# Will this change to a Trainium2 kernel pass its check?

The kernel runs 3 model parts in a row (gptneo, yuan, nllbd) on the 8 cores of one Trainium2 chip. It is written with Tile and Bass and kept as a source tree under src/, which a build step joins into one file. The check builds it, runs it in the instruction-level simulator with the race detector on, and compares the outputs with a reference. The source before the change passes.

## The change

~~~diff
--- a/src/common/vectors.py
+++ b/src/common/vectors.py
@@ -3,6 +3,7 @@
          "nllbd_g_c": (64, 8), "nllbd_b_c": (72, 8), "nllbd_g_m": (80, 8), "nllbd_b_m": (88, 8)}
 BIASES = {"gptneo_b_up": (0, 8), "nllbd_b_up": (8, 4), "nllbd_b_q": (12, 1), "nllbd_b_k": (13, 1), "nllbd_b_v": (14, 1),
           "nllbd_b_cq": (15, 1), "nllbd_b_ck": (16, 1), "nllbd_b_cv": (17, 1)}
+ROWS = {v: at - 8 for v, (at, _) in BIASES.items() if at >= 8}
 EARLY = ("gptneo_g_m", "gptneo_b_m", "gptneo_b_up")
 EARLY_GAINS, EARLY_BIASES = 32, 8
 def place(arena):
--- a/src/nllbd/claim.py
+++ b/src/nllbd/claim.py
@@ -1,4 +1,4 @@
-ON_DVE = ("n_stat", "n_xn", "n_h", "n_q", "n_p", "n_pt", "n_mt", "n_hid", "n_part", "n_ys", "n_out0", "n_out1")
+ON_DVE = ("n_stat", "n_xn", "n_h", "n_q", "n_p", "n_pt", "n_mt", "n_hid", "n_part", "n_ys", "n_out0", "n_out1", "n_t", "n_qkv")
 ON_ACT = ("n_e", "n_xn", "n_h", "n_hid", "n_part")
 def run(k):
     for n in ON_DVE:
--- a/src/nllbd/config.py
+++ b/src/nllbd/config.py
@@ -6,9 +6,9 @@
 TURN_BANKS = (2, 3)
 MEM_BANKS = (4, 5, 6)
 CK_BANK, CV_BANK = 7, 4
-QKV_BANKS = (4, 5, 6)
+PRODUCT_BANK = 6
 SELF_BANK, SELF_TURN, SELF_MIX = 7, 2, 3
-CQ_BANK, CROSS_BANKS, CROSS_TURN, CROSS_MIX = 6, (4, 5), (2, 3), 7
+CROSS_BANKS, CROSS_TURN, CROSS_MIX = (4, 5), (2, 3), 7
 ON_DVE = 5
 WARM_BANK = 7
 UP_BANKS, DOWN_BANKS, SUM_BANK = (4, 5), (6, 7), 4
--- a/src/nllbd/cross.py
+++ b/src/nllbd/cross.py
@@ -1,19 +1,15 @@
-from src.common import soft, warm
-from src.nllbd import mixing
-from src.nllbd.config import CQ_BANK, CROSS_BANKS, CROSS_MIX, CROSS_TURN, MEM_TILES, TILES
-from src.nllbd.self_in import query
-def run(k, tiles, landed):
-    nc, pe, h = k.nc, k.pe, k.sb("n_h")
-    out = k.bank(CQ_BANK)[:, 0:128]
-    pe.wait(landed)
-    for t in range(TILES):
-        pe.wait(tiles[t])
-        m = nc.tensor.matmul(out=out, lhsT=k.sb("n_wcq")[:, t, :], rhs=h[:, t, :], start=t == 0, stop=t == TILES - 1)
-    q = query(k, out, "nllbd_b_cq", pe.mark(m))
-    pe.wait(q)
+from src.common import evac, soft, turn, warm
+from src.nllbd import mixing, raw
+from src.nllbd.config import CROSS_BANKS, CROSS_MIX, CROSS_TURN, MEM_TILES, PRODUCT_BANK, TURN_BANKS
+def run(k, tiles, minus, root):
+    nc, pe, rows = k.nc, k.pe, k.sb("n_qkv")
+    out = k.bank(PRODUCT_BANK)[:, 0:128]
+    pe.wait(raw.applied(k, rows[:, 0:128], out, 384, 128, raw.products(k, tiles, ("cq",), out, None), minus, root))
+    q = turn.blocks(k, TURN_BANKS[0], [rows[:, 0:128]])
+    pe.wait(evac.copy(k, k.dve, k.sb("n_q")[:], k.half(TURN_BANKS[0])[:, 0:128], q))
     s = [k.bank(b)[:, 0:384] for b in CROSS_BANKS]
     ready = [pe.mark(nc.tensor.matmul(out=s[i], lhsT=k.sb("n_q")[:], rhs=k.sb("n_ck")[:, i, :], start=True, stop=True)) for i in range(2)]
-    warm.run(k, CQ_BANK, 10)
+    warm.run(k, PRODUCT_BANK, 10)
     e, p, cv = k.sb("n_e"), k.sb("n_p"), k.sb("n_cv")
     ready = soft.rows(k, s, [e[:, i, :] for i in range(2)], [p[:, i, :] for i in range(2)], k.sb("n_stat")[:, 24:28], ready)
     groups = [([p[:, i, a * 128:a * 128 + 128] for a in range(MEM_TILES)], [cv[:, a, i, :] for a in range(MEM_TILES)]) for i in range(2)]
--- a/src/nllbd/loads.py
+++ b/src/nllbd/loads.py
@@ -13,17 +13,18 @@
 def memory(k, after):
     k.sp.wait(*after)
     _whole(k, "n_mem", "mem", MEM_TILES)
-    _tiled(k, ("ck", "cv"))
+    _tiled(k, ("q", "k", "v", "ck", "cv"))
 def self_weights(k, after):
-    qkv = _tiled(k, ("q", "k", "v"), after)
+    k.sp.wait(*after)
     line = _line(k, "n_bo", "o")
     _whole(k, "n_wo", "w_o", TILES)
-    return qkv, line
+    _tiled(k, ("cq",))
+    return line
 def cross_weights(k, after):
-    q, = _tiled(k, ("cq",), after)
+    k.sp.wait(*after)
     line = _line(k, "n_bco", "co")
     _whole(k, "n_wco", "w_co", TILES)
-    return q, line
+    return line
 def mlp_weights(k, after):
     up = k.stream.load("n_up", k.ins["nllbd_w_up"].rearrange("(p k) n -> p k n", k=TILES), after=after)
     return up, _whole(k, "n_down", "w_down", HIDDEN)
--- a/src/nllbd/memory.py
+++ b/src/nllbd/memory.py
@@ -1,7 +1,7 @@
 from src.common import evac, turn
 from src.common.vectors import bias
 from src.common.kinds import FN, OP
-from src.nllbd.config import CK_BANK, CV_BANK, MEM_BANKS, MEM_TILES, TILES
+from src.nllbd.config import CK_BANK, CV_BANK, MEM_BANKS, MEM_TILES, SCALE, TILES
 def turned(k):
     mem, memt, points = k.sb("n_mem"), k.sb("n_memt"), []
     for a in range(MEM_TILES):
@@ -22,9 +22,10 @@
     p = k.pe.mark(m)
     ck, b = k.sb("n_ck"), bias(k, "nllbd_b_ck")
     k.dve.wait(p)
-    k.dve.mark(nc.vector.tensor_scalar(out=ck[0:64, 0, :], in0=out[0:64], scalar1=b[0:64], scalar2=None, op0=OP.add))
+    k.dve.mark(nc.vector.tensor_scalar(out=ck[0:64, 0, :], in0=out[0:64], scalar1=b[0:64], scalar2=SCALE, op0=OP.add, op1=OP.mult))
     k.act.wait(p)
-    k.act.mark(nc.scalar.activation(out=ck[64:128, 1, :], in_=out[64:128], func=FN.Identity, bias=b[64:128], scale=1.0))
+    k.act.wait(k.act.mark(nc.scalar.mul(out=k.sb("n_bck")[64:128], in_=b[64:128], mul=SCALE)))
+    k.act.mark(nc.scalar.activation(out=ck[64:128, 1, :], in_=out[64:128], func=FN.Identity, bias=k.sb("n_bck")[64:128], scale=SCALE))
     out = k.bank(CV_BANK)[:, 0:384].rearrange("p (a f) -> p a f", a=MEM_TILES)
     for a in range(MEM_TILES):
         for t in range(TILES):
--- a/src/nllbd/plan.py
+++ b/src/nllbd/plan.py
@@ -7,6 +7,7 @@
                ("n_kp", [128, 2, 128], BF), ("n_vp", [128, 2, 128], BF))
     arena.plan("flow", 0, ("n_xn", [128, 1024], BF), ("n_h", [128, 8, 128], BF), ("n_q", [128, 128], BF), ("n_e", [128, 2, 384], F32), ("n_p", [128, 2, 384], BF),
                ("n_pt", [128, 6, 128], BF), ("n_mt", [128, 128], BF), ("n_hid", [128, 4, 128], BF), ("n_part", [128, 8, 128], BF), ("n_ys", [128, 128], BF),
-               ("n_out0", [128, 512], BF), ("n_out1", [128, 512], BF), ("n_y1", [128, 2048], BF), ("n_stat", [128, 32], F32))
+               ("n_out0", [128, 512], BF), ("n_out1", [128, 512], BF), ("n_y1", [128, 2048], BF), ("n_stat", [128, 32], F32), ("n_shift", [128, 16], F32),
+               ("n_gw", [128, 512], F32), ("n_bw", [128, 512], F32), ("n_t", [128, 384], F32), ("n_qkv", [128, 384], BF), ("n_bck", [128, 1], F32))
     arena.plan("mail", 16 * KB, ("mixa", [128, 8, 128], BF), ("mixc", [128, 8, 128], BF), ("parts1", [128, 8, 128], BF), ("y2", [128, 8, 128], BF))
 
--- /dev/null
+++ b/src/nllbd/raw.py
@@ -0,0 +1,64 @@
+from src.common import evac, norm, turn, warm
+from src.common.consts import EPS
+from src.common.kinds import FN, OP
+from src.common.vectors import GAINS, ROWS, gain
+from src.nllbd.config import TILES, TURN_BANKS, WARM_BANK
+from src.nllbd.residual import banks
+HALF = TILES // 2
+def constants(k, which, names, at, bank):
+    nc, pe, n = k.nc, k.pe, 128 * len(names)
+    out = k.bank(bank)
+    for dest, vector in (("n_gw", "nllbd_g_" + which), ("n_bw", "nllbd_b_" + which)):
+        col, _ = GAINS[vector]
+        for j, name in enumerate(names):
+            w, part = k.sb("n_w" + name), out[:, j * 128:j * 128 + 128]
+            for t in range(TILES):
+                v = k.sb("gains_b")[:, col + t:col + t + 1].broadcast_to([128, 128])
+                m = nc.tensor.matmul(out=part, lhsT=v, rhs=w[:, t, :], start=j == t == 0, stop=False, skip_group_check=True)
+            if dest == "n_bw" and name != "v":
+                row = ROWS["nllbd_b_" + name]
+                pick = k.sb("ident")[0:10, row:row + 1].broadcast_to([10, 128])
+                m = nc.tensor.matmul(out=part, lhsT=pick, rhs=k.sb("bias_rows1")[:], start=False, stop=False, skip_group_check=True)
+        p = evac.copy(k, k.dve, k.sb(dest)[:, at:at + n], out[:, 0:n], pe.mark(m))
+        pe.wait(p)
+def shift_by(k, rows, ready):
+    nc, dve, stat = k.nc, k.dve, k.sb("n_shift")
+    for i, piece in enumerate(rows):
+        dve.wait(ready)
+        p = dve.mark(nc.vector.bn_stats(out=stat[:, 4 + 6 * i:10 + 6 * i], in_=piece))
+    dve.wait(p)
+    dve.wait(dve.mark(nc.vector.bn_aggr(out=stat[:, 0:2], in_=stat[:, 4:4 + 6 * len(rows)])))
+    return dve.mark(nc.vector.tensor_scalar(out=stat[:, 2:3], in0=stat[:, 0:1], scalar1=-1.0, scalar2=None, op0=OP.mult))
+def turned(k, which, ready, shifted, warmth):
+    nc, act, dve = k.nc, k.act, k.dve
+    x, xb, h, stat, shift = banks(k), k.sb("n_xn"), k.sb("n_h"), k.sb("n_stat"), k.sb("n_shift")
+    halves = [xb[:, 0:512], xb[:, 512:1024]]
+    dve.wait(ready[0], shifted)
+    first = dve.mark(nc.vector.tensor_scalar(out=halves[0], in0=x[0], scalar1=shift[:, 0:1], scalar2=None, op0=OP.subtract))
+    act.wait(ready[1], shifted)
+    second = act.mark(nc.scalar.activation(out=halves[1], in_=x[1], func=FN.Identity, bias=shift[:, 2:3], scale=1.0))
+    warm.run(k, WARM_BANK, warmth)
+    k.pe.wait(first, second)
+    low = turn.blocks(k, TURN_BANKS[0], [xb[:, t::TILES] for t in range(HALF)])
+    high = turn.blocks(k, TURN_BANKS[1], [xb[:, t::TILES] for t in range(HALF, TILES)])
+    p = norm.moments(k, halves, stat, [first, second])
+    dve.wait(p)
+    minus = dve.mark(nc.vector.tensor_scalar(out=stat[:, 3:4], in0=stat[:, 0:1], scalar1=-1.0, scalar2=None, op0=OP.mult))
+    g = gain(k, "nllbd_g_" + which)
+    tiles = turn.scaled_dve(k, TURN_BANKS[0], h, g[:, 0:HALF], None, low) + turn.scaled_act(k, TURN_BANKS[1], h[:, HALF:TILES, :], g[:, HALF:TILES], None, high)
+    return tiles, minus, norm.inverse_root(k, stat[:, 2:3], stat[:, 1:2], EPS["nllbd"], p)
+def products(k, tiles, names, out, landed):
+    for j, name in enumerate(names):
+        k.pe.wait(landed)
+        for t in range(TILES):
+            k.pe.wait(tiles[t])
+            m = k.nc.tensor.matmul(out=out[:, j * 128:j * 128 + 128], lhsT=k.sb("n_h")[:, t, :], rhs=k.sb("n_w" + name)[:, t, :],
+                                   start=j == t == 0, stop=t == TILES - 1, skip_group_check=True)
+    return k.pe.mark(m)
+def applied(k, out, product, at, n, ready, minus, root):
+    nc, dve, stat, t = k.nc, k.dve, k.sb("n_stat"), k.sb("n_t")[:, 0:n]
+    dve.wait(ready, minus)
+    p = dve.mark(nc.vector.scalar_tensor_tensor(out=t, in0=k.sb("n_gw")[:, at:at + n], scalar=stat[:, 3:4], in1=product, op0=OP.mult, op1=OP.add))
+    dve.wait(p, root)
+    return dve.mark(nc.vector.scalar_tensor_tensor(out=out, in0=t, scalar=stat[:, 2:3], in1=k.sb("n_bw")[:, at:at + n], op0=OP.mult, op1=OP.add))
+
--- a/src/nllbd/self_in.py
+++ b/src/nllbd/self_in.py
@@ -1,30 +1,23 @@
-from src.common.vectors import bias
+from src.common import evac, turn
 from src.common.kinds import FN, OP
-from src.nllbd.config import QKV_BANKS, SCALE, TILES
-def query(k, source, name, ready):
-    k.dve.wait(ready)
-    return k.dve.mark(k.nc.vector.tensor_scalar(out=k.sb("n_q")[:], in0=source, scalar1=bias(k, name), scalar2=SCALE, op0=OP.add, op1=OP.mult))
-def run(k, tiles, landed):
-    nc, pe, act, h = k.nc, k.pe, k.act, k.sb("n_h")
-    banks = [k.bank(b)[:, 0:128] for b in QKV_BANKS]
-    done = []
-    for i, n in enumerate("qkv"):
-        w = k.sb("n_w" + n)
-        pe.wait(landed[i])
-        for t in range(TILES):
-            pe.wait(tiles[t])
-            a, b = (h, w) if n == "v" else (w, h)
-            m = nc.tensor.matmul(out=banks[i], lhsT=a[:, t, :], rhs=b[:, t, :], start=t == 0, stop=t == TILES - 1)
-        done.append(pe.mark(m))
-    q = query(k, banks[0], "nllbd_b_q", done[0])
-    act.wait(done[1])
-    k.dve.wait(done[1])
-    b, kp = bias(k, "nllbd_b_k"), k.sb("n_kp")
-    kp = (act.mark(nc.scalar.activation(out=kp[0:64, 0, :], in_=banks[1][0:64], func=FN.Identity, bias=b[0:64], scale=1.0)),
-          k.dve.mark(nc.vector.tensor_scalar(out=kp[64:128, 1, :], in0=banks[1][64:128], scalar1=b[64:128], scalar2=None, op0=OP.add)))
-    k.dve.wait(done[2])
+from src.nllbd import raw
+from src.nllbd.config import PRODUCT_BANK, SCALE, TURN_BANKS
+NAMES = ("q", "k", "v")
+def run(k, tiles, minus, root):
+    nc, rows, kp, vp = k.nc, k.sb("n_qkv"), k.sb("n_kp"), k.sb("n_vp")
+    out = k.bank(PRODUCT_BANK)[:, 0:384]
+    p = raw.applied(k, rows[:], out, 0, 384, raw.products(k, tiles, NAMES, out, None), minus, root)
+    k.pe.wait(p)
+    q = turn.blocks(k, TURN_BANKS[0], [rows[:, 0:128]])
+    key = turn.blocks(k, TURN_BANKS[1], [rows[:, 128:256]])
+    source = k.half(TURN_BANKS[1])[:, 0:128]
+    k.act.wait(key)
+    k0 = k.act.mark(nc.scalar.activation(out=kp[0:64, 0, :], in_=source[0:64], func=FN.Copy, scale=SCALE))
+    q = evac.copy(k, k.dve, k.sb("n_q")[:], k.half(TURN_BANKS[0])[:, 0:128], q)
+    k.dve.wait(key)
+    k1 = k.dve.mark(nc.vector.tensor_scalar(out=kp[64:128, 1, :], in0=source[64:128], scalar1=SCALE, scalar2=None, op0=OP.mult))
+    k.pool.wait(p)
     for i in range(2):
-        own = slice(i * 64, i * 64 + 64)
-        vp = k.dve.mark(nc.vector.tensor_copy(out=k.sb("n_vp")[:, i, own], in_=banks[2][:, own]))
-    return q, kp, vp
+        v = k.pool.mark(nc.gpsimd.tensor_copy(out=vp[:, i, i * 64:i * 64 + 64], in_=rows[:, 256 + i * 64:320 + i * 64]))
+    return q, (k0, k1), v
 
--- a/src/nllbd/self_mix.py
+++ b/src/nllbd/self_mix.py
@@ -1,6 +1,6 @@
 from src.common import soft, warm
 from src.nllbd import mixing
-from src.nllbd.config import QKV_BANKS, SELF_BANK, SELF_MIX, SELF_TURN
+from src.nllbd.config import PRODUCT_BANK, SELF_BANK, SELF_MIX, SELF_TURN
 def mask(k):
     k.nc.tensor.matmul(out=k.bank(SELF_BANK)[:, 0:256], lhsT=k.sb("ident")[:], rhs=k.sb("mask")[:], start=True, stop=False)
 def run(k, q, kp, vp):
@@ -8,7 +8,7 @@
     k.pe.wait(q, *kp)
     m = k.nc.tensor.matmul(out=s, lhsT=k.sb("n_q")[:], rhs=k.sb("n_kp")[:].rearrange("p h r -> p (h r)"), start=False, stop=True)
     point = k.pe.mark(m)
-    warm.run(k, QKV_BANKS[0], 10)
+    warm.run(k, PRODUCT_BANK, 10)
     pr = [p[:, i, 0:128] for i in range(2)]
     ready = soft.rows(k, [s[:, i * 128:i * 128 + 128] for i in range(2)], [e[:, i, 0:128] for i in range(2)], pr, k.sb("n_stat")[:, 24:28], [point],
                       s.rearrange("p (h r) -> p h r", h=2))
--- a/src/schedule.py
+++ b/src/schedule.py
@@ -3,8 +3,8 @@
 from src.common.kernel import Kernel
 from src.gptneo import down, loads as g_loads, norm as g_norm, plan as g_plan, reduce, up
 from src.gptneo.config import TURN_BANKS
-from src.nllbd.config import CQ_BANK, UP_BANKS, WARM_BANK
-from src.nllbd import claim, cross, finish, loads as n_loads, memory, mlp, plan as n_plan, residual, rows, self_in, self_mix
+from src.nllbd.config import PRODUCT_BANK, UP_BANKS, WARM_BANK
+from src.nllbd import claim, cross, finish, loads as n_loads, memory, mlp, plan as n_plan, raw, residual, rows, self_in, self_mix
 from src.yuan import keys, loads as y_loads, norm as y_norm, out, plan as y_plan, project, rope, scores, soften, values
 from src.yuan.config import AHEAD, CHUNKS, EARLY
 def shards(cols, rows, vec):
@@ -74,26 +74,29 @@
     with k.stage("yuan_out"):
         claim.run(k)
         out.run(k)
+        residual.begin(k)
+        shifted = raw.shift_by(k, [k.sb("y0")[:, c * 512:c * 512 + 512] for c in range(2)], None)
+        raw.constants(k, "a", self_in.NAMES, 0, PRODUCT_BANK)
         memory_turned = memory.turned(k)
-        residual.begin(k)
-        memory.projected(k, memory_turned)
     x.gather(k.arena.peek("y1")[:], k.arena.peek("y_ys")[:])
     with k.stage("nllbd_self"):
         ready = residual.add_first(k)
-        qkv, line = n_loads.self_weights(k, ready[:1])
-        tiles = rows.normed(k, residual.banks(k), "a", ready, 26)
+        line = n_loads.self_weights(k, ready[:1])
         self_mix.mask(k)
-        self_mix.run(k, *self_in.run(k, tiles, qkv))
+        self_mix.run(k, *self_in.run(k, *raw.turned(k, "a", ready, shifted, 10)))
         residual.add_bias(k, "n_bo", line)
-        warm.run(k, WARM_BANK, 36)
     x.gather(k.arena.peek("mixa")[:], k.arena.peek("n_mt")[:])
+    with k.stage("nllbd_memory"):
+        memory.projected(k, memory_turned)
+        raw.constants(k, "c", ("cq",), 384, PRODUCT_BANK)
+        warm.run(k, WARM_BANK, 8)
     with k.stage("nllbd_cross"):
         come, ready = residual.add_projected(k, "mixa", "n_wo")
-        q, line = n_loads.cross_weights(k, (come,))
-        tiles = rows.normed(k, residual.banks(k), "c", ready)
-        cross.run(k, tiles, q)
+        line = n_loads.cross_weights(k, (come,))
+        shifted = raw.shift_by(k, residual.banks(k)[:1], ready[0])
+        cross.run(k, *raw.turned(k, "c", ready, shifted, 8))
         residual.add_bias(k, "n_bco", line)
-        warm.run(k, CQ_BANK, 24)
+        warm.run(k, PRODUCT_BANK, 24)
     nc.sync.dma_start(out=outs[0][:, :], in_=k.arena.peek("y0")[:])
     x.gather(k.arena.peek("mixc")[:], k.arena.peek("n_mt")[:])
     with k.stage("yuan_rows"):
~~~

## Review

The change moves the nllbd normalisation behind the products and adds tiles n_shift, n_gw, n_bw, n_t, n_qkv and n_bck. The diff also changes the stages of src/schedule.py. This read asks in which order plans, loads, stages and exchanges are issued in the first part.

~~~text
$ cat -n src/schedule.py | sed -n '1,80p'
1	from src.common import consts, vectors, warm
2	from src.common.exchange import Exchange
3	from src.common.kernel import Kernel
4	from src.gptneo import down, loads as g_loads, norm as g_norm, plan as g_plan, reduce, up
5	from src.gptneo.config import TURN_BANKS
6	from src.nllbd.config import CQ_BANK, UP_BANKS, WARM_BANK
7	from src.nllbd import claim, cross, finish, loads as n_loads, memory, mlp, plan as n_plan, residual, rows, self_in, self_mix
8	from src.yuan import keys, loads as y_loads, norm as y_norm, out, plan as y_plan, project, rope, scores, soften, values
9	from src.yuan.config import AHEAD, CHUNKS, EARLY
10	def shards(cols, rows, vec):
11	    heads = (None, cols[1], None, None)
12	    return {**g_loads.shards(cols, rows, vec), **y_loads.shards(cols, heads), **n_loads.shards(cols, rows, vec)}
13	def run(tc, ins, outs, stack):
14	    k = Kernel(tc, ins, outs, stack)
15	    nc = tc.nc
16	    consts.place(k.arena)
17	    vectors.place(k.arena)
18	    g_plan.place(k.arena)
19	    y_plan.place(k.arena)
20	    n_plan.place(k.arena)
21	    x = Exchange(k, stack, ["parts0", "y0", "mix", "y1", "mixa", "mixc", "parts1", "y2"], 8)
22	    with k.stage("gptneo"):
23	        landed = g_loads.inputs(k)
24	        ups, downs = g_loads.weights(k)
25	        small = vectors.load_early(k)
26	        ident = consts.make(k)
27	        late = vectors.load_late(k)
28	        k.table("exp")
29	        spread = vectors.spread_early(k, small, ident, TURN_BANKS[1])
30	        h = g_norm.run(k, landed, spread, ident)
31	        k.table("gelu")
32	        hid, up_read = up.run(k, h, ups)
33	        key_loads = [y_loads.cache(k, "k", c, (up_read,)) for c in range(AHEAD)]
34	        y_loads.weights(k)
35	        k.table("exp")
36	        vectors.spread_late(k, late, TURN_BANKS[0])
37	        down.run(k, hid, downs)
38	    x.swap_rows(k.arena.peek("parts0")[:], k.arena.peek("g_part")[:])
39	    free, turned = {}, []
40	    with k.stage("yuan_keys"):
41	        landed = key_loads + [y_loads.cache(k, "k", c, ()) for c in range(AHEAD, CHUNKS)]
42	        for c in range(EARLY):
43	            turned.append(keys.turn_chunk(k, c, landed[c], free))
44	    with k.stage("gptneo_sum"):
45	        reduce.run(k)
46	    x.gather_rows(k.arena.peek("y0")[:], k.arena.peek("g_ys")[:])
47	    with k.stage("yuan"):
48	        for c in range(EARLY, AHEAD):
49	            turned.append(keys.turn_chunk(k, c, landed[c], free))
50	        warm.run(k, WARM_BANK, 48)
51	        tiles, root = y_norm.run(k)
52	        qk, v, projected = project.run(k, tiles, root)
53	        turned.append(keys.turn_chunk(k, AHEAD, landed[AHEAD], free))
54	        qt, new = rope.run(k, qk)
55	        k.pool.wait(projected)
56	        memory.clear(k)
57	        emptied, kept = [], []
58	        for c in range(CHUNKS):
59	            if len(turned) < CHUNKS:
60	                turned.append(keys.turn_chunk(k, len(turned), landed[len(turned)], free))
61	            scored = scores.chunk(k, c, turned[c][0], qt, emptied, kept)
62	        landed = [y_loads.cache(k, "v", c, (turned[c][1],)) for c in range(CHUNKS)]
63	        normed, diag = soften.rows(k, kept[-1], new)
64	        weights = soften.columns(k, normed)
65	        values.begin(k, v, diag)
66	        for c in range(CHUNKS):
67	            mixed = values.chunk(k, c, landed[c], weights)
68	            if c % values.HALF == values.HALF - 1:
69	                values.finish(k, c // values.HALF, mixed)
70	        y_loads.out_weights(k, mixed)
71	        n_loads.memory(k, (projected, scored, kept[-1]))
72	        warm.run(k, WARM_BANK, 44)
73	    x.gather(k.arena.peek("mix")[:], k.arena.peek("y_mt")[:].rearrange("e h t -> e (h t)"))
74	    with k.stage("yuan_out"):
75	        claim.run(k)
76	        out.run(k)
77	        memory_turned = memory.turned(k)
78	        residual.begin(k)
79	        memory.projected(k, memory_turned)
80	    x.gather(k.arena.peek("y1")[:], k.arena.peek("y_ys")[:])
~~~

schedule.py line 71 loads memory behind projected, scored and kept[-1]. This read asks how stage, bank and sb of the kernel class track use.

~~~text
$ cat -n src/common/kernel.py | sed -n '1,46p'
1	from contextlib import contextmanager
2	from src.common.arena import Arena
3	from src.common.banks import Banks
4	from src.common.lane import Lane
5	from src.common.stream import Stream
6	class Kernel:
7	    def __init__(self, tc, ins, outs, stack):
8	        nc = tc.nc
9	        self.tc, self.nc, self.ins, self.outs = tc, nc, ins, outs
10	        self.arena, self.banks = Arena(nc, stack), Banks(nc)
11	        self.sb, self.bank, self.half = self.arena.__getitem__, self.banks.floats, self.banks.halves
12	        self.pe, self.act = Lane(tc, "pe", nc.tensor), Lane(tc, "act", nc.scalar)
13	        self.dve, self.pool = Lane(tc, "dve", nc.vector), Lane(tc, "pool", nc.gpsimd)
14	        self.sp = Lane(tc, "sp", nc.sync)
15	        self.lanes = [self.pe, self.act, self.dve, self.pool, self.sp]
16	        self.section, self.done = 0, None
17	        self.stream = Stream(self)
18	        self.tables = {"exp": "natural_log_exp_and_others", "gelu": "gelu_apprx_tanh_and_others"}
19	    def lists(self, point, *tensors):
20	        self.done.setdefault((point.sem, point.value), []).extend(t[:] for t in tensors)
21	    def ends(self, point, *names):
22	        self.named.update(names)
23	        self.lists(point, *(self.arena.peek(n) for n in names))
24	    def set_apart(self):
25	        if (self.dve.sem, self.dve.count) in self.done:
26	            self.dve.mark(self.nc.vector.memset(self.sb("pad")[:, 0:1], 0.0))
27	        if (self.act.sem, self.act.count) in self.done:
28	            self.act.mark(self.nc.scalar.copy(out=self.sb("pad")[:, 1:2], in_=self.sb("eps")[:, 0:1]))
29	    def table(self, which):
30	        self.nc.scalar.preload_act_table_set(self.tables[which])
31	    @contextmanager
32	    def stage(self, name):
33	        self.section += 1
34	        self.done, self.named = {}, set()
35	        for lane in self.lanes:
36	            lane.restart(self.section)
37	        self.stream.restart()
38	        self.arena.used.clear()
39	        self.banks.used.clear()
40	        with self.tc.tile_critical(name=name, done=self.done):
41	            yield
42	            self.set_apart()
43	            last = [(lane.sem, lane.count) for lane in self.lanes if lane.count]
44	            used = [self.arena.peek(n) for n in sorted(self.arena.used - self.named)] + [self.banks.banks[i] for i in sorted(self.banks.used)]
45	            for key in last:
46	                self.done.setdefault(key, []).extend(t[:] for t in used)
~~~

Schedule lines 74 to 79 show memory.turned and memory.projected inside stage yuan_out before the change. This look asks where every tile of the arena is placed, with region, offset and shape.

~~~text
$ grep -rnE 'arena\.plan|^ +\("[a-z]|^ +\*|\[128, .*(BF|F32)\)|alloc_|after=' src
src/gptneo/plan.py:3:    arena.plan("flow", 0, ("g_up", [128, 16, 1024], BF), ("g_down", [128, 8, 2048], BF))
src/gptneo/plan.py:4:    arena.plan("work", 0, ("g_x", [128, 2048], BF), ("g_xn", [128, 2048], BF), ("g_h", [128, 16, 128], BF))
src/gptneo/plan.py:5:    arena.plan("work", 12 * 1024, ("g_stat", [128, 28], F32))
src/gptneo/plan.py:6:    arena.plan("work", 4 * 1024, ("g_part", [128, 2048], BF), ("g_hid", [128, 8, 128], BF))
src/gptneo/plan.py:7:    arena.plan("work", 12 * 1024, ("g_ys", [16, 2048], BF))
src/gptneo/plan.py:8:    arena.plan("mail", 0, ("parts0", [128, 2048], BF), ("y0", [128, 2048], BF))
src/nllbd/plan.py:4:    arena.plan("keys", 0, *((f"n_w{n}", [128, 8, 128], BF) for n in ("q", "k", "v", "cq", "ck", "cv")), ("n_wo", [128, 8, 1024], BF),
src/nllbd/plan.py:5:               ("n_wco", [128, 8, 1024], BF), ("n_up", [128, 8, 512], BF), ("n_down", [128, 4, 1024], BF), ("n_bo", [1, 1024], BF), ("n_bco", [1, 1024], BF))
src/nllbd/plan.py:6:    arena.plan("near", 0, ("n_mem", [128, 3, 1024], BF), ("n_memt", [128, 8, 384], BF), ("n_ck", [128, 2, 384], BF), ("n_cv", [128, 3, 2, 128], BF),
src/nllbd/plan.py:7:               ("n_kp", [128, 2, 128], BF), ("n_vp", [128, 2, 128], BF))
src/nllbd/plan.py:8:    arena.plan("flow", 0, ("n_xn", [128, 1024], BF), ("n_h", [128, 8, 128], BF), ("n_q", [128, 128], BF), ("n_e", [128, 2, 384], F32), ("n_p", [128, 2, 384], BF),
src/nllbd/plan.py:9:               ("n_pt", [128, 6, 128], BF), ("n_mt", [128, 128], BF), ("n_hid", [128, 4, 128], BF), ("n_part", [128, 8, 128], BF), ("n_ys", [128, 128], BF),
src/nllbd/plan.py:10:               ("n_out0", [128, 512], BF), ("n_out1", [128, 512], BF), ("n_y1", [128, 2048], BF), ("n_stat", [128, 32], F32))
src/nllbd/plan.py:11:    arena.plan("mail", 16 * KB, ("mixa", [128, 8, 128], BF), ("mixc", [128, 8, 128], BF), ("parts1", [128, 8, 128], BF), ("y2", [128, 8, 128], BF))
src/nllbd/loads.py:6:def _tiled(k, names, after=()):
src/nllbd/loads.py:7:    return [k.stream.load("n_w" + n, k.ins["nllbd_w_" + n].rearrange("(p k) n -> p k n", k=TILES), after=after) for n in names]
src/nllbd/loads.py:28:    up = k.stream.load("n_up", k.ins["nllbd_w_up"].rearrange("(p k) n -> p k n", k=TILES), after=after)
src/common/arena.py:28:            self.tensors[name] = self.nc.alloc_sbuf_tensor_at(name, shape, dtype, offset=self.start[region] + at)
src/common/banks.py:4:        self.banks = [nc.alloc_psum_tensor(f"bank{i}", [128, 512], F32) for i in range(8)]
src/common/stream.py:6:        self.sems = [k.tc.alloc_semaphore(f"load{i}") for i in range(RING)]
src/common/stream.py:12:    def load(self, name, source, part=None, after=(), run=None):
src/common/stream.py:27:        sem = self.groups[label] = k.tc.alloc_semaphore(label)
src/common/lane.py:8:        self.engine, self.sem = engine, tc.alloc_semaphore(name)
src/common/consts.py:6:    arena.plan("fixed", 0, ("ident_f", [128, 128], F32), ("ident", [128, 128], BF), ("eighth", [128, 128], BF), ("fold_f", [128, 2 * SPAN], F32), ("fold", [128, 2 * SPAN], BF), ("blocks", [128, RUN], F32),
src/common/consts.py:7:               ("mask", [128, 256], BF), ("ones", [1, 128], BF), ("slots_f", [128, 16], F32), ("slots", [128, 16], BF), ("eps", [128, 2], F32), ("pad", [128, 2], F32))
src/common/vectors.py:9:    arena.plan("fixed", 2336, ("gains_b", [128, 96], BF), ("gains", [128, 96], F32), ("bias_rows0", [8, 128], BF), ("bias_rows1", [10, 128], BF),
src/common/vectors.py:10:               ("biases", [128, 18], F32), ("turn_row", [1, 128], BF), ("turn", [128, 128], F32), ("g_bd", [4, 512], BF), ("n_bd", [1, 128], BF))
src/common/vectors.py:27:              ("n_bd", part(0, 128), ins["nllbd_b_down"].rearrange("(a n) -> a n", a=1))]
src/yuan/plan.py:5:    arena.plan("flow", 0, *((f"y_kv{c}", [128, BLOCKS, 128], BF) for c in range(CHUNKS)))
src/yuan/plan.py:6:    arena.plan("keys", 0, ("y_kt", [128, CHUNKS * BLOCKS, 128], BF))
src/yuan/plan.py:7:    arena.plan("keys", 44 * KB, ("y_pn", [128, RUN, PACK, 2, SPAN], BF))
src/yuan/plan.py:8:    arena.plan("near", 0, *((f"y_w{n}", [128, 16, 256], BF) for n in "qkvo"))
src/yuan/plan.py:9:    arena.plan("near", 16 * KB, ("y_blk", [128, PACK, 2, RUN, GROUPS], BF))
src/yuan/plan.py:10:    arena.plan("work", 0, ("y_h", [128, 16, 128], BF), ("y_qk", [128, 4, 2, 64], F32), ("y_t1", [128, 4, 2, 64], F32), ("y_t2", [128, 4, 2, 64], F32),
src/yuan/plan.py:11:               ("y_rot", [128, 4, 2, 64], BF), ("y_qt", [128, 128, 2], BF), ("y_dg", [128, 2, 128], BF), ("y_pe", [128, RUN, 2, SPAN], F32),
src/yuan/plan.py:12:               ("y_mt", [128, 2, 128], BF), ("y_vnew", [128, 2, 128], BF), ("y_ys", [128, 256], BF))
src/yuan/plan.py:13:    arena.plan("work", 0, ("y_high", [128, RUN, GROUPS, PACK], BF), ("y_low", [128, RUN, GROUPS, PACK], BF))
src/yuan/plan.py:14:    arena.plan("near", 0, ("y_own0", [128, BLOCKS, PACK, 2], F32), ("y_own1", [128, BLOCKS, PACK, 2], F32), ("y_sum", [128, BLOCKS, PACK], F32))
src/yuan/plan.py:15:    arena.plan("work", 6 * KB, ("y_sq1", [128, 1024], BF), ("y_sq2", [128, 1024], BF))
src/yuan/plan.py:16:    arena.plan("fixed", 7 * KB - 64, ("y_stat", [128, 16], F32))
(42 lines in all)
~~~

Flow holds n_shift, n_gw, n_bw, n_t, n_qkv and n_bck behind n_stat, over tiles y_kv of the yuan stage by yuan/plan.py line 5. Kernel lines 33 to 46 end a stage by listing used tensors under each lane's last count. The diff uses mark and wait on dve, act, pe and pool, and wait on sp. This look asks what a mark and a wait of a lane do, and whether a wait accepts None.

~~~text
$ grep -rnE '^' src/common/lane.py
1:from typing import NamedTuple
2:class Point(NamedTuple):
3:    sem: object
4:    value: int
5:    section: int
6:class Lane:
7:    def __init__(self, tc, name, engine):
8:        self.engine, self.sem = engine, tc.alloc_semaphore(name)
9:        self.section, self.count, self.seen = 0, 0, {}
10:    def restart(self, section):
11:        self.section, self.count, self.seen = section, 0, {}
12:    def mark(self, instruction):
13:        instruction.then_inc(self.sem, 1)
14:        self.count += 1
15:        return Point(self.sem, self.count, self.section)
16:    def wait(self, *points):
17:        for p in points:
18:            if p is not None and p.section == self.section and self.seen.get(p.sem.num, 0) < p.value:
19:                self.engine.wait_ge(p.sem, p.value)
20:                self.seen[p.sem.num] = p.value
~~~

Lane.wait line 18 drops points of other sections and None. New raw.turned warms WARM_BANK 7 after self_mix.mask wrote SELF_BANK 7. This look asks which columns warm.run writes.

~~~text
$ grep -rnE '^' src/common/warm.py
1:def run(k, bank, n):
2:    for _ in range(n):
3:        m = k.nc.tensor.matmul(out=k.bank(bank)[:, 0:256], lhsT=k.sb("ident")[:], rhs=k.sb("mask")[:], start=True, stop=True, skip_group_check=True)
4:    k.pe.mark(m)
~~~

warm.run line 3 writes ident times mask into columns 0:256 with start and stop True and the group check skipped. Hazards named so far: unclaimed flow tiles over y_kv, the shared bank 7 of mask and warm, moved weight loads, moved memory.projected. This read asks which banks and waits memory.py uses.

~~~text
$ cat -n src/nllbd/memory.py | sed -n '1,36p'
1	from src.common import evac, turn
2	from src.common.vectors import bias
3	from src.common.kinds import FN, OP
4	from src.nllbd.config import CK_BANK, CV_BANK, MEM_BANKS, MEM_TILES, TILES
5	def turned(k):
6	    mem, memt, points = k.sb("n_mem"), k.sb("n_memt"), []
7	    for a in range(MEM_TILES):
8	        p = turn.blocks(k, MEM_BANKS[a], [mem[:, a, t::TILES] for t in range(TILES)])
9	        lane = k.act if a == 1 else k.dve
10	        points.append(evac.copy(k, lane, memt[:, :, a * 128:a * 128 + 128], k.half(MEM_BANKS[a]).rearrange("p (t r) -> p t r", t=TILES), p))
11	    return points
12	def clear(k):
13	    for n in ("n_ck", "n_cv", "n_kp", "n_vp"):
14	        p = k.pool.mark(k.nc.gpsimd.memset(k.sb(n)[:], 0.0))
15	    return p
16	def projected(k, ready):
17	    nc, memt = k.nc, k.sb("n_memt")
18	    k.pe.wait(*ready)
19	    out = k.bank(CK_BANK)[:, 0:384]
20	    for t in range(TILES):
21	        m = nc.tensor.matmul(out=out, lhsT=k.sb("n_wck")[:, t, :], rhs=memt[:, t, :], start=t == 0, stop=t == TILES - 1)
22	    p = k.pe.mark(m)
23	    ck, b = k.sb("n_ck"), bias(k, "nllbd_b_ck")
24	    k.dve.wait(p)
25	    k.dve.mark(nc.vector.tensor_scalar(out=ck[0:64, 0, :], in0=out[0:64], scalar1=b[0:64], scalar2=None, op0=OP.add))
26	    k.act.wait(p)
27	    k.act.mark(nc.scalar.activation(out=ck[64:128, 1, :], in_=out[64:128], func=FN.Identity, bias=b[64:128], scale=1.0))
28	    out = k.bank(CV_BANK)[:, 0:384].rearrange("p (a f) -> p a f", a=MEM_TILES)
29	    for a in range(MEM_TILES):
30	        for t in range(TILES):
31	            m = nc.tensor.matmul(out=out[:, a, :], lhsT=memt[:, t, a * 128:a * 128 + 128], rhs=k.sb("n_wcv")[:, t, :],
32	                                 start=a == t == 0, stop=t == TILES - 1, skip_group_check=True)
33	    k.dve.wait(k.pe.mark(m))
34	    for i in range(2):
35	        own = slice(i * 64, i * 64 + 64)
36	        k.dve.mark(nc.vector.tensor_copy(out=k.sb("n_cv")[:, :, i, own], in_=out[:, :, own]))
~~~

raw.py calls banks of residual. This look asks what begin, add_first, add_bias, add_projected and banks do, with their waits.

~~~text
$ grep -rnE '^' src/nllbd/residual.py
1:from src.nllbd.config import ROW_BANKS, TILES
2:def banks(k):
3:    return [k.bank(b) for b in ROW_BANKS]
4:def begin(k):
5:    for c, out in enumerate(banks(k)):
6:        k.nc.tensor.matmul(out=out, lhsT=k.sb("ident")[:], rhs=k.sb("y0")[:, c * 512:c * 512 + 512], start=True, stop=False, skip_group_check=True)
7:def add_first(k):
8:    points = []
9:    for c, out in enumerate(banks(k)):
10:        more = k.sb("y1")[:, 2 * c:2 * c + 2, :].rearrange("p r f -> p (r f)")
11:        points.append(k.pe.mark(k.nc.tensor.matmul(out=out, lhsT=k.sb("ident")[:], rhs=more, start=False, stop=False, skip_group_check=True)))
12:    return points
13:def add_bias(k, line, landed=None):
14:    k.pe.wait(landed)
15:    for c, out in enumerate(banks(k)):
16:        k.nc.tensor.matmul(out=out, lhsT=k.sb("ones")[:], rhs=k.sb(line)[:, c * 512:c * 512 + 512], start=False, stop=False, skip_group_check=True)
17:def add_projected(k, box, weights):
18:    mix, w, points = k.sb(box), k.sb(weights), []
19:    for c, out in enumerate(banks(k)):
20:        for t in range(TILES):
21:            if c == 0 and t == 1:
22:                come = k.pe.mark(m)
23:            m = k.nc.tensor.matmul(out=out, lhsT=mix[:, t, :], rhs=w[:, t, c * 512:c * 512 + 512], start=False, stop=t == TILES - 1, skip_group_check=True)
24:        points.append(k.pe.mark(m))
25:    return come, points
~~~

Residual.add_bias lines 13 to 16 marks nothing, and the diff drops warm.run with its mark after it in nllbd_self, so the last PE mark no longer covers these matmuls. This look asks what docs say of done and of uncovered accesses.

~~~text
$ grep -rnE 'done=|tile_critical' docs
(library or docs, not printed)
~~~

In the new nllbd_memory stage, ACT reads bank 7 in projected, line 27, and warm then writes bank 7; only the DVE copy is awaited by PE in raw.constants. This look asks whether evac.copy waits for ACT.

~~~text
$ grep -rnE '^' src/common/evac.py
1:def copy(k, lane, out, source, ready):
2:    lane.wait(ready)
3:    return lane.mark(k.nc.vector.tensor_copy(out=out, in_=source) if lane is k.dve else k.nc.scalar.copy(out=out, in_=source))
~~~

By the grep in docs, 02-tile.md has critical section rules from line 118 on; line 118 says that Tile puts no waits of its own among the instructions of one body. The open question on add_bias without a later mark remains. This read asks what Tile does with such a body.

~~~text
$ cat -n docs/trainium-docs/programming-models/02-tile.md | sed -n '116,166p'
(library or docs, not printed)
~~~

The q, k and v weights now land in keys 0 to 6 KB during the yuan stage, over y_kt, behind scored. This read asks whether scored covers the last reader of y_kt.

~~~text
$ cat -n src/yuan/scores.py | sed -n '1,24p'
1	from src.common.kinds import OP
2	from src.yuan.config import BLOCKS, CHUNKS, PACK, PER_CHUNK, RUN, SCORE_BANKS
3	def chunk(k, c, keys, queries, emptied, kept):
4	    nc, dve, pool, kt, qt = k.nc, k.dve, k.pool, k.sb("y_kt"), k.sb("y_qt")
5	    out = k.bank(SCORE_BANKS[c % 2])[:, 0:BLOCKS * RUN].rearrange("p (n q) -> p n q", q=RUN)
6	    k.pe.wait(queries, *keys, *emptied[c - 2:c - 1] if c > 1 else ())
7	    for j in range(BLOCKS):
8	        group = c * PER_CHUNK + j // RUN
9	        m = nc.tensor.matmul(out=out[:, j, :], lhsT=kt[:, c * BLOCKS + j, :], rhs=qt[:, group * PACK:group * PACK + PACK, :].rearrange("e b h -> e (b h)"),
10	                             start=j == 0, stop=j == BLOCKS - 1, skip_group_check=True)
11	    p = k.pe.mark(m)
12	    own = k.sb(f"y_own{c % 2}")
13	    dve.wait(p, *kept[c - 2:c - 1] if c > 1 else ())
14	    mine = k.sb("blocks")[:].unsqueeze(1).broadcast_to([128, BLOCKS, RUN])
15	    emptied.append(dve.mark(nc.vector.tensor_tensor(out=own[:].rearrange("p n b h -> p n (b h)"), in0=out, in1=mine, op=OP.mult)))
16	    lane, engine = (dve, nc.vector) if c == CHUNKS - 1 else (pool, nc.gpsimd)
17	    score = k.sb("y_sum")
18	    lane.wait(emptied[-1], *kept[-1:])
19	    lane.wait(lane.mark(engine.tensor_tensor(out=score[:], in0=own[:, :, :, 0], in1=own[:, :, :, 1], op=OP.add)))
20	    score = score[:].rearrange("p (n a) b -> p n a b", a=RUN)
21	    high, low = (k.sb(n)[:, :, c * PER_CHUNK:c * PER_CHUNK + PER_CHUNK, :].rearrange("p a n b -> p n a b") for n in ("y_high", "y_low"))
22	    lane.wait(lane.mark(engine.tensor_copy(out=high, in_=score)))
23	    kept.append(lane.mark(engine.tensor_tensor(out=low, in0=score, in1=high, op=OP.subtract)))
24	    return p
~~~

evac.copy waits only for its given point, so the ACT read of bank 7 meets no later PE wait; scores line 11 covers y_kt. This look asks how the race detector decides an unordered pair, also in PSUM.

~~~text
$ grep -rnE '[Rr]ace detector|race_detector|detect_race|happens.before' docs
(library or docs, not printed)
~~~

The last grep pointed to 02-psum.md line 206: unordered accesses by two engines to one bank and quadrant are reported, whatever the bytes. That decides the bank 7 pair of ACT and warm in nllbd_memory.

## Verdict

1. The change moves memory.projected into a new stage nllbd_memory, followed there by raw.constants and warm.run on WARM_BANK 7. Before, projected closed stage yuan_out, and Tile ordered bank 7 at the stage edge through the done entries of kernel.py lines 43 to 46.
2. CK_BANK is also 7. In projected, ACT reads out[64:128] of bank 7 for n_ck; the mark of that activation is discarded.
3. PE then fills bank 4 and bank 6. Its waits in raw.constants are for evac.copy on DVE (evac.py lines 2 and 3), and DVE waits in that stage for PE marks, not for ACT. memory_turned belongs to another section, so lane.py line 18 drops it.
4. warm.py line 3 writes bank 7, columns 0:256, on 128 partitions. Nothing orders it after the ACT read; 02-tile.md line 118 says that Tile puts no waits of its own among the instructions of one body, and 02-psum.md line 206 says such a pair is reported. This should fire.
5. Early q, k, v loads over y_kt are covered: schedule.py line 71 waits for scored, marked after the PE reads at scores.py line 11.
6. Flow tiles over y_kv are aliases that Tile orders at stage edges (02-tile.md line 154).
7. add_bias without a later mark is followed on the same ROW_BANKS by PE itself in add_projected.
8. warm rewrites bank 7 inside the mask's group in nllbd_self; it writes the same mask values.

Forecast: data race.

## The check

~~~text
tile_stack_gptneo_yuan_nllbd.py: 49 modules, 1175 lines
E   concourse.bass_interp.WorkerRaceCondition: Worker process crashed during simulation: 1 (exit code 1), 2 (exit code 1), 3 (exit code 1), 4 (exit code 1), 5 (exit code 1), 6 (exit code 1), 7 (exit code 1), 8 (exit code 1)
E   Worker 1 raised bass_rust.PsumBankConflict: PSUM bank conflict (core 0): PE WRITE(bank7) and the earlier Activation READ(bank7) both use PSUM bank 7, partitions 64-95, and nothing orders them: the earlier instruction is Activation instruction #80 and engine PE is only synchronized with Activation instructions through #78. Two engines may not access one 2048-byte PSUM bank within the same 32-partition quadrant at the same time, reads included and whether or not their bytes overlap (here partitions 64-127 on Activation and 0-127 on PE): the bank is one single-ported RAM per partition and the hardware does not arbitrate. On trn2 the NEFF runs to completion and NRT reports TRAINIUM_NC_ERROR_TYPE_PSUM_COLLISION (NRT_EXEC_COMPLETED_WITH_ERR, code 1004), a colliding read can return corrupted data and a colliding Activation or DVE write is mostly dropped; measured for every pairing of a PE write, an Activation read or write and a DVE read or write in one block, clean across quadrants and across banks. Order the two with a semaphore wait, or put them on different banks. (neuron-cc's sched
E   Prior Instruction I-2333 : ACT Activation wait:S[DMAHOSTGEN0_88]>=32 out=[dt.bfloat16@timed_kernel/n_ck_178_set+49536:[[768, 64], [1, 384]]] in=[dt.float32@bank7_set+32768:[[512, 64], [1, 384]], dt.float32@timed_kernel/n_bck_201_set+64:[[1, 64], [1, 1]], 0.125, 0] func=ActivationFunctionType.Identity  update:S[act]++1 layer=timed_kernel
E   Current Instruction I-2384 :  PE Matmult wait:S[dve]>=148 out=[dt.float32@bank7_set:[[512, 128], [1, 256]]] in=[dt.bfloat16@timed_kernel/mask_102_set:[[256, 128], [1, 256]], dt.bfloat16@timed_kernel/ident_97_set:[[128, 128], [1, 128]]] start_tensor_calc=True stop_tensor_calc=True tile_size=(128, 128) tile_position=(0, 0)  layer=timed_kernel
E   Prior READ AP: PhysicalAccessPattern(ap=[[512, 64], [1, 384]], offset=32768, dtype=dt.float32, dynamic_ap_info=None, memref='bank7', memsetref='bank7_set', shape_register=None, bass_ap=None)
E   Current WRITE AP: PhysicalAccessPattern(ap=[[512, 128], [1, 256]], offset=0, dtype=dt.float32, dynamic_ap_info=None, memref='bank7', memsetref='bank7_set', shape_register=None, bass_ap=None)
E   Prior Instruction Traceback:
E     File "test_sim_stack_gptneo_yuan_nllbd.py", line 1161, in test_tile_stack_gptneo_yuan_nllbd
E       _rtest()
E     File "test_sim_stack_gptneo_yuan_nllbd.py", line 867, in test_tile_stack_gptneo_yuan_nllbd
E       _ret = tile_stack_gptneo_yuan_nllbd_kernel(tc, ins, outs)
E     File "src/main.py:9, in tile_stack_gptneo_yuan_nllbd_kernel
E       schedule__run(tc, ins, outs, stack)
E     File "src/schedule.py:90, in schedule__run
E       nllbd_memory__projected(k, memory_turned)
E     File "src/nllbd/memory.py:28, in nllbd_memory__projected
E       k.act.mark(nc.scalar.activation(out=ck[64:128, 1, :], in_=out[64:128], func=common_kinds__FN.Identity, bias=k.sb("n_bck")[64:128], scale=nllbd_config__SCALE))
E   Current Instruction Traceback:
E     File "test_sim_stack_gptneo_yuan_nllbd.py", line 1161, in test_tile_stack_gptneo_yuan_nllbd
E       _rtest()
E     File "test_sim_stack_gptneo_yuan_nllbd.py", line 867, in test_tile_stack_gptneo_yuan_nllbd
E       _ret = tile_stack_gptneo_yuan_nllbd_kernel(tc, ins, outs)
E     File "src/main.py:9, in tile_stack_gptneo_yuan_nllbd_kernel
E       schedule__run(tc, ins, outs, stack)
E     File "src/schedule.py:92, in schedule__run
E       common_warm__run(k, nllbd_config__WARM_BANK, 8)
E     File "src/common/warm.py:3, in common_warm__run
E       m = k.nc.tensor.matmul(out=k.bank(bank)[:, 0:256], lhsT=k.sb("ident")[:], rhs=k.sb("mask")[:], start=True, stop=True, skip_group_check=True)
E   (The other workers' errors are in this exception's `raised`, and on stderr.)
1 failed
~~~

## Finding the cause

The check confirmed the predicted race: PE's warm matmul on bank 7 meets ACT's read I-2333 from memory.py line 28, with PE synchronized with ACT only through instruction 78. The mask group did not appear in the printed error. The question for this run is whether moving that warm to PRODUCT_BANK, whose DVE copy PE has already awaited, lets the kernel pass.

The message names PsumBankConflict on core 0: the PE write of bank 7 from schedule.py line 92 (warm.run on WARM_BANK, 8 repeats) and the earlier ACT read of bank 7, partitions 64-127, from memory.py line 28. Both now lie in stage nllbd_memory. PE marks the ck product, ACT evacuates partitions 64-127 of it into n_ck and its mark is discarded. PE goes on to bank 4 and bank 6, waiting in raw.constants only for DVE copies, and DVE waits there for PE marks. So PE reaches warm with no order after ACT instruction 80. The change set this off by putting projected and a warm on bank 7 into one section; before, projected ended yuan_out and a stage edge lay between them.

~~~diff
--- a/src/schedule.py
+++ b/src/schedule.py
@@ -89,7 +89,7 @@
     with k.stage("nllbd_memory"):
         memory.projected(k, memory_turned)
         raw.constants(k, "c", ("cq",), 384, PRODUCT_BANK)
-        warm.run(k, WARM_BANK, 8)
+        warm.run(k, PRODUCT_BANK, 8)
     with k.stage("nllbd_cross"):
         come, ready = residual.add_projected(k, "mixa", "n_wo")
         line = n_loads.cross_weights(k, (come,))
~~~

The kernel likely passes. Bank 6 is free at that point, since raw.constants makes PE wait for the last DVE copy out of it, and the warm keeps its 8 matmuls. The next write of bank 7 comes in nllbd_cross, behind a stage edge that Tile orders.

~~~text
tile_stack_gptneo_yuan_nllbd.py: 49 modules, 1175 lines
Relative error of output 0 in the simulator: 2.825e-03
Relative error of output 1 in the simulator: 4.173e-03
Relative error of output 2 in the simulator: 6.424e-03
1 passed
~~~

## Why

The change moves memory.projected into the stage nllbd_memory and ends that stage with warm.run on WARM_BANK, 7. In src/nllbd/memory.py line 28, ACT reads partitions 64-127 of bank 7 into n_ck, and the point that its mark returns is not used. In raw.constants, PE waits for DVE copies out of bank 6, which do not order it after that read. The check raised PsumBankConflict between this read, ACT instruction 80, and the warm matmul of src/schedule.py line 92; PE was synchronized with ACT only through 78. Changing just that warm's bank to PRODUCT_BANK, 6, gave a pass, which isolates the pair.

In these runs, a warm matmul on bank 7 failed behind an unordered ACT read of that bank in one stage; projected as its stage's last call, before the change, and the warm on bank 6, afterwards, held.

Read before the verdict: src/schedule.py:1-80, src/common/kernel.py:1-46, src/nllbd/memory.py:1-36, docs/trainium-docs/programming-models/02-tile.md:116-166, src/yuan/scores.py:1-24.
